# Will this change to a Trainium2 kernel pass its check?

The kernel runs 3 model parts in a row (olmo, olmoed, whisper) on the 8 cores of one Trainium2 chip. It is written with Tile and Bass and kept as a source tree under src/, which a build step joins into one file. The check builds it, runs it in the instruction-level simulator with the race detector on, and compares the outputs with a reference. The source before the change passes.

## The change

~~~diff
--- a/src/common/constants.py
+++ b/src/common/constants.py
@@ -1,10 +1,18 @@
-from src.common.isa import ALU, BF, CORES, F32, P
+from src.common.isa import ALU, CORES, F32, P
 NEG = -(2.0**100)
 def select(g, t, pattern, mult, *, base=0, keep=ALU.not_equal, fill=1.0):
     g.affine_select(out=t, in_=t, compare_op=keep, fill=fill, base=base, pattern=pattern, channel_multiplier=mult)
 def selector(g, t, rows, fill=1.0):
+    g.memset(t, 0.0)
     for r in range(CORES):
         select(g, t, [[-1, rows]], 1, base=-rows * r, fill=fill)
+def diagonal(g, t, fill=1.0):
+    g.memset(t, 0.0)
+    select(g, t, [[-1, t.shape[1]]], 1, fill=fill)
+def triangle(g, t, inside, outside, *, lower=True, strict=False):
+    sign = 1 if lower else -1
+    g.memset(t, inside)
+    select(g, t, [[-sign, t.shape[1]]], sign, keep=ALU.is_gt if strict else ALU.is_ge, fill=outside)
 class Constants:
     def __init__(self, nc, area):
         self.nc = nc
@@ -17,12 +25,10 @@
     def build(self):
         g = self.nc.gpsimd
         self.nc.vector.memset(self.zeros[:], 0.0)
-        g.memset(self.ident[:], 0.0)
-        select(g, self.ident[:], [[-1, P]], 1)
+        diagonal(g, self.ident[:])
         g.memset(self.ones[:], 1.0)
         g.memset(self.spread[:], 0.0)
         select(g, self.spread[:], [[-1, 8], [1, P]], -8)
         g.tensor_copy(self.ident_f[:], self.ident[:])
-        g.memset(self.causal[:], 0.0)
-        select(g, self.causal[:], [[-1, P]], 1, keep=ALU.is_ge, fill=NEG)
+        triangle(g, self.causal[:], 0.0, NEG)
 
--- a/src/common/handover.py
+++ b/src/common/handover.py
@@ -7,6 +7,8 @@
     die, w = CORES // 2, halves.shape[2]
     add = lambda m: k.nc.vector.tensor_tensor(out=x[:, w * m : w * (m + 1)], in0=halves[:, m], in1=halves[:, die + m], op=ALU.add)
     return [add(m) for m in range(die)][0]
+def store_slots(k, out, slots):
+    store(k, out.rearrange("(r t) (b c) -> (t b) r c", r=CORES, b=8), slots)
 def store(k, out, rows, queue=None):
     (queue or k.nc.scalar).dma_start(out=out, in_=rows)
 
--- a/src/common/isa.py
+++ b/src/common/isa.py
@@ -11,4 +11,7 @@
 CHIP = [list(range(CORES))]
 ALL8 = ("core_a", "core_b", "hbm")
 PAIRS = ("core_a", "core_b")
+def shards(columns="", rows="", vectors="", axes=ALL8):
+    cuts = ((columns, (None, axes)), (rows, (axes, None)), (vectors, (axes,)))
+    return {name: cut for names, cut in cuts for name in names.split()}
 
--- a/src/common/order.py
+++ b/src/common/order.py
@@ -19,7 +19,7 @@
         engine.wait_ge(self.sems[hop], self.count[hop] if count is None else count)
 class Fill:
     def __init__(self):
-        self.units = []
+        self.units, self.late = [], []
     def add(self, fn, *args):
         self.units.append((fn, args))
     def emit(self, n):
@@ -28,6 +28,13 @@
             fn(*args)
     def drain(self):
         self.emit(len(self.units))
+        self.flush()
+    def later(self, fn, *args, **how):
+        self.late.append((fn, args, how))
+    def flush(self):
+        while self.late:
+            fn, args, how = self.late.pop(0)
+            fn(*args, **how)
 def apart(k, a, b, why):
     k.tc.declare_no_dep(a.ins, b.ins, reason=why)
 
--- /dev/null
+++ b/src/common/place.py
@@ -0,0 +1,28 @@
+import concourse.bass as bass
+from src.common.isa import AF, ALU, F32
+def own(k, n):
+    return bass.ds(k.pid * n, n)
+def of_member(k, n, team):
+    return bass.ds(k.pid % team * n, n)
+def of_team(k, n, team):
+    return bass.ds(k.pid // team * n, n)
+class Side:
+    def __init__(self, k, area):
+        nc, one_bits = k.nc, 0x3F800000
+        self.v = nc.vector
+        one, self.second, self.first = (k.tile(n, [128, 1], F32, area) for n in ("one", "second", "first"))
+        nc.vector.memset(one[:], 1.0)
+        nc.scalar.activation(self.second[:], one[:], AF.Copy, scale=nc.scalar.to_reg((k.pid & 1) * one_bits))
+        nc.vector.tensor_scalar(self.first[:], self.second[:], -1.0, 1.0, ALU.mult, ALU.add)
+    def choose(self, out, first, second):
+        n = out.shape[0]
+        self.v.tensor_scalar(out, second, self.second[0:n, :], None, ALU.mult)
+        self.v.scalar_tensor_tensor(out, first, self.first[0:n, :], out, ALU.mult, ALU.add)
+    def keep_on_first(self, out, src, factor):
+        self.v.tensor_scalar(out, src, self.first[0 : out.shape[0], :], factor, ALU.mult, ALU.mult)
+    def clear_on_second(self, t, rows, tmp):
+        n = t.shape[0]
+        self.v.tensor_scalar(tmp, rows, self.second[0:n, :], -1.0, ALU.mult, ALU.mult)
+        self.v.tensor_scalar(tmp, tmp, 1.0, None, ALU.add)
+        self.v.tensor_scalar(t, t, tmp, None, ALU.mult)
+
--- a/src/common/products.py
+++ b/src/common/products.py
@@ -1,3 +1,4 @@
+from src.common.isa import F32, P
 def contract(k, out, lhsT, rhs, steps, first=True, last=True, **how):
     steps = list(steps)
     for n, i in enumerate(steps):
@@ -5,15 +6,29 @@
 def copies(k, letters):
     engine = {"A": k.nc.scalar.copy, "D": k.nc.vector.tensor_copy}
     return [engine[c] for c in letters]
+def column_blocks(k, out, width, letters, bank, product):
+    for n, copy in enumerate(copies(k, letters)):
+        ps, cols = bank(n), slice(width * n, width * (n + 1))
+        product(ps[:], cols)
+        copy(out[:, cols], ps[:])
 def transposes(k, ps, blocks, ident=None):
     for j, block in enumerate(blocks):
         k.nc.tensor.transpose(ps[:, j], block, k.c.ident[:] if ident is None else ident)
 def identity_products(k, ps, blocks, first=True, last=True):
     for j, block in enumerate(blocks):
         k.nc.tensor.matmul(ps[:, j], block, k.c.ident[:], start=first and j == 0, stop=last, skip_group_check=True)
-def column_blocks(k, out, width, letters, bank, product):
-    for n, copy in enumerate(copies(k, letters)):
-        ps, cols = bank(n), slice(width * n, width * (n + 1))
-        product(ps[:], cols)
-        copy(out[:, cols], ps[:])
+def row_on_all(k, ps, row, start=True, stop=True):
+    k.nc.tensor.matmul(ps, k.c.ones[0:1, :], row, start=start, stop=stop)
+def spread_rows(k, ps, rows):
+    for j in range(8):
+        k.nc.tensor.matmul(ps, k.c.spread[:, j], rows[:, j], start=j == 0, stop=j == 7, skip_group_check=True)
+def keep_warm(k, n, bank, cols=512):
+    if n:
+        ps = k.bank(bank, [P, 512], F32, "warm")
+        for _ in range(n):
+            k.nc.tensor.matmul(ps[:, 0:cols], k.c.zeros[:, 0:P], k.c.zeros[:, 0:cols], start=True, stop=True)
+def keep_warm_in(k, n, ps):
+    rhs = k.c.zeros[:].rearrange("p (a b) -> p a b", a=4)
+    for _ in range(n):
+        k.nc.tensor.matmul(ps, k.c.zeros[:, 0:P], rhs, start=False, stop=False, skip_group_check=True)
 
--- a/src/common/rope.py
+++ b/src/common/rope.py
@@ -1,5 +1,5 @@
-from src.common.isa import ALU, F32, P
-from src.common.spread import spread_rows
+from src.common.isa import ALU, P
+from src.common.products import spread_rows
 from src.common.stream import Load
 HALF = 64
 def angle_load(k, area, tiles, at=None):
--- a/src/common/spread.py
+++ /dev/null
@@ -1,6 +0,0 @@
-def row_on_all(k, ps, row, start=True, stop=True):
-    k.nc.tensor.matmul(ps, k.c.ones[0:1, :], row, start=start, stop=stop)
-def spread_rows(k, ps, rows):
-    for j in range(8):
-        k.nc.tensor.matmul(ps, k.c.spread[:, j], rows[:, j], start=j == 0, stop=j == 7, skip_group_check=True)
-
--- a/src/common/warm.py
+++ /dev/null
@@ -1,10 +0,0 @@
-from src.common.isa import F32, P
-def keep_warm(k, n, bank, cols=512):
-    if n:
-        ps = k.bank(bank, [P, 512], F32, "warm")
-        for _ in range(n):
-            k.nc.tensor.matmul(ps[:, 0:cols], k.c.zeros[:, 0:P], k.c.zeros[:, 0:cols], start=True, stop=True)
-def keep_warm_in(k, n, ps):
-    for _ in range(n):
-        k.nc.tensor.matmul(ps, k.c.zeros[:, 0:P], k.c.zeros[:].rearrange("p (a b) -> p a b", a=4), start=False, stop=False, skip_group_check=True)
-
--- a/src/olmo/config.py
+++ b/src/olmo/config.py
@@ -1,4 +1,4 @@
-from src.common.isa import ALL8, CORES, P
+from src.common.isa import CORES, P, shards
 T = 256
 NT = T // P
 D = 2048
@@ -16,10 +16,5 @@
 def tokens(i):
     return slice(i * P, (i + 1) * P)
 def input_shard_spec():
-    columns, rows, own = (None, ALL8), (ALL8, None), (ALL8,)
-    return {
-        **dict.fromkeys(("w_q", "w_k", "w_v", "w_o", "w_gate", "w_up"), columns),
-        "w_down": rows,
-        **dict.fromkeys(("g_qn", "g_kn", "g_a2"), own),
-    }
+    return shards("w_q w_k w_v w_o w_gate w_up", "w_down", "g_qn g_kn g_a2")
 
--- a/src/olmo/constants.py
+++ b/src/olmo/constants.py
@@ -1,13 +1,12 @@
 from src.common.constants import select, selector
 from src.common.isa import ALU, CORES, F32, P
-from src.common.spread import row_on_all
+from src.common.products import row_on_all
 from src.olmo.config import CW
 def first_constants(k):
     g = k.nc.gpsimd
     g.memset(k.tile("rep8", [8, P], area="const")[:], 0.0)
     select(g, k.rep8[:], [[0, 16], [-1, 8]], 1)
-    g.memset(k.tile("sel4", [4 * CORES, 4], F32, "const")[:], 0.0)
-    selector(g, k.sel4[:], 4)
+    selector(g, k.tile("sel4", [4 * CORES, 4], F32, "const")[:], 4)
 def late_constants(k):
     g = k.nc.gpsimd
     g.memset(k.tile("blk", [P, P], F32, "const")[:], 1.0)
--- a/src/olmo/loads.py
+++ b/src/olmo/loads.py
@@ -1,5 +1,5 @@
-import concourse.bass as bass
 from src.common.isa import P
+from src.common.place import own
 from src.common.rope import angle_load
 from src.common.stream import Load, as_row
 from src.olmo.config import CW, D, E, F, KT, NT, TOK
@@ -37,6 +37,6 @@
     src = k.ins["w_down"].rearrange("(k p) n -> p k n", p=P)
     k.down_loads = [Load((t, src[:, 2 * q : 2 * q + 2, :])) for q, t in enumerate(k.wd)]
 def load_own_rows(k):
-    rows = k.ins["x"].rearrange("(i r) d -> r i d", i=NT)[bass.ds(k.pid * TOK, TOK), :, :]
+    rows = k.ins["x"].rearrange("(i r) d -> r i d", i=NT)[own(k, TOK), :, :]
     k.stream.now(k.tile("xown", [P, NT, CW])[:], rows.rearrange("t i (b c) -> (t b) i c", b=8), k.nc.scalar)
 
--- a/src/olmo/stages.py
+++ b/src/olmo/stages.py
@@ -1,7 +1,7 @@
 from src.common.handover import rows_to_all
 from src.common.isa import F32, P
+from src.common.products import keep_warm, keep_warm_in
 from src.common.rope import spread_angles
-from src.common.warm import keep_warm, keep_warm_in
 from src.olmo.attention import (
     exps, heads_T, maxima, open_scores, probabilities, probs_T, qk_scales, scale_keys, scale_queries, scores, send_mix, softmax_tiles,
 )
--- a/src/olmoed/attention.py
+++ b/src/olmoed/attention.py
@@ -1,10 +1,9 @@
 from src.common.isa import AF, ALU, BF, F32
 from src.common.constants import NEG
 from src.common.norms import inv_rms, send_sums, sum_squares
-from src.common.products import transposes
+from src.common.products import row_on_all, transposes
 from src.common.rope import HALF, rotate, spread_angles, tables
 from src.common.softmax import exponents, normalize
-from src.common.spread import row_on_all
 from src.olmoed.config import DC, EPS, HD, HL, SCORE_SCALE, T
 TURNS = [T, 4 * HL, HALF]
 def rotation_tables(k):
--- a/src/olmoed/config.py
+++ b/src/olmoed/config.py
@@ -1,4 +1,4 @@
-from src.common.isa import ALL8, CORES
+from src.common.isa import ALL8, CORES, shards
 T = 128
 D = 2048
 DC = D // CORES
@@ -17,12 +17,9 @@
 SCORE_SCALE = 0.088388348
 STEP = 7
 def input_shard_spec():
-    columns, experts = (None, ALL8), (ALL8, None, None)
     return {
-        **dict.fromkeys(("w_q", "w_k", "w_v"), columns),
-        **dict.fromkeys(("g_qn", "g_kn"), (ALL8,)),
-        **dict.fromkeys(("w_gate", "w_up"), experts),
-        "w_o": (ALL8, None),
+        **shards("w_q w_k w_v", "w_o", "g_qn g_kn"),
+        **dict.fromkeys(("w_gate", "w_up"), (ALL8, None, None)),
         "w_down": ("core_a", None, ("core_b", "hbm")),
     }
 def bcast_mid(ap, n):
--- a/src/olmoed/constants.py
+++ b/src/olmoed/constants.py
@@ -1,25 +1,22 @@
-import concourse.bass as bass
-from src.common.constants import select, selector
-from src.common.isa import ALU, CORES, F32
-from src.common.spread import spread_rows
+from src.common.constants import diagonal, selector, triangle
+from src.common.isa import CORES, F32
+from src.common.place import of_team, own
+from src.common.products import spread_rows
 from src.olmoed.config import CAP, D, KT, STEP, T, TEAM, TR, X, XC, XT
 def constants(k):
-    nc, g = k.nc, k.nc.gpsimd
-    g.memset(k.tile("half_ident", [128, 128], area="const")[:], 0.0)
-    select(g, k.half_ident[:], [[-1, 128]], 1, fill=0.5)
-    g.memset(k.tile("before", [128, 128], area="const")[:], 1.0)
-    select(g, k.before[:], [[1, 128]], -1, keep=ALU.is_gt, fill=0.0)
+    g = k.nc.gpsimd
+    diagonal(g, k.tile("half_ident", [128, 128], area="const")[:], 0.5)
+    triangle(g, k.tile("before", [128, 128], area="const")[:], 1.0, 0.0, lower=False, strict=True)
     g.iota(
         k.tile("iota", [128, CAP], F32, "const")[:], pattern=[[1, CAP]], base=0, channel_multiplier=0,
         allow_small_or_imprecise_dtypes=True,
     )
-    g.memset(k.tile("statsel", [2 * CORES, 2], F32, "const")[:], 0.0)
-    selector(g, k.statsel[:], 2, fill=1.0 / D)
+    selector(g, k.tile("statsel", [2 * CORES, 2], F32, "const")[:], 2, fill=1.0 / D)
     g.tensor_copy(k.tile("all_k", [2 * CORES, T], F32, "const")[:], k.statsel[:, 1:2].to_broadcast([2 * CORES, T]))
     g.memset(k.tile("rowsel", [128, TR, STEP], area="const")[:], 0.0)
     selector(g, k.rowsel[:, :, 0], TR)
     g.memset(k.tile("own", [128, TR, STEP], area="const")[:], 0.0)
-    nc.scalar.copy(out=k.own[:, :, 0:1], in_=k.c.ident[:, bass.ds(k.pid * TR, TR)].unsqueeze(2))
+    k.nc.scalar.copy(out=k.own[:, :, 0:1], in_=k.c.ident[:, own(k, TR)].unsqueeze(2))
 def spread_input_gain(k):
     ps = k.turn([128, KT])
     spread_rows(k, ps[:], k.g_a_rows[:])
@@ -35,6 +32,6 @@
     every = k.tile("gates_all", [T, X], F32, "early2")
     k.nc.vector.tensor_copy(out=every[:], in_=ps[:])
     k.tile("gates", [T, XT + XC], F32, "slots")
-    for cols, first, n in ((k.gates[:, 0:XT], k.pid // TEAM * XT, XT), (k.gates[:, XT:], k.pid * XC, XC)):
-        k.nc.scalar.copy(out=cols, in_=every[:, bass.ds(first, n)])
+    for out, at in ((k.gates[:, 0:XT], of_team(k, XT, TEAM)), (k.gates[:, XT:], own(k, XC))):
+        k.nc.scalar.copy(out=out, in_=every[:, at])
 
--- a/src/olmoed/experts.py
+++ b/src/olmoed/experts.py
@@ -1,9 +1,8 @@
-import concourse.bass as bass
 from src.common.isa import AF, ALU, BF, F32
 from src.common.norms import inv_rms, sum_squares
 from src.common.order import Pipeline
-from src.common.products import copies, transposes
-from src.common.warm import keep_warm
+from src.common.place import of_member
+from src.common.products import copies, keep_warm, transposes
 from src.olmoed.config import CAP, D, DT, EPS, F, T, TEAM, XC, bcast_mid
 from src.olmoed.plan import WARM
 def gathered(k, n, i, rhs, ps):
@@ -27,7 +26,7 @@
     sum_squares(k, k.rstd2[:], k.x2[:], k.tile("sq_junk2", [T, D], area="late")[:])
     inv_rms(k, k.rstd2[:], k.rstd2[:], EPS, 1.0 / D)
     nc.scalar.preload_act_table_set("silu_and_others")
-    nc.scalar.copy(out=k.tile("x2_cols", [T, DT], area="late")[:], in_=k.x2[:, bass.ds(k.pid % TEAM * DT, DT)])
+    nc.scalar.copy(out=k.tile("x2_cols", [T, DT], area="late")[:], in_=k.x2[:, of_member(k, DT, TEAM)])
 def gate_up_half(k, c, wait=0):
     for n, (ps, name) in enumerate(((k.ps_g, "w_gate"), (k.ps_u, "w_up"))):
         if n:
@@ -61,6 +60,6 @@
         copy(out=k.hidT[:, 2 * n : 2 * n + 2], in_=ps[:])
 def exchange_hidden(k):
     src = k.hidT[:].rearrange("p k c -> p (k c)")
-    k.nc.scalar.copy(out=k.hid_all[:, bass.ds(k.pid % TEAM, 1)], in_=src.unsqueeze(1))
+    k.nc.scalar.copy(out=k.hid_all[:, of_member(k, 1, TEAM)], in_=src.unsqueeze(1))
     k.ex.to_team(k.hid_all, src, "hidden", TEAM)
 
--- a/src/olmoed/overflow.py
+++ b/src/olmoed/overflow.py
@@ -1,7 +1,7 @@
-import concourse.bass as bass
 from src.common.exchange import GATHER
 from src.common.isa import AF, ALU, BF, F32
 from src.common.norms import inv_rms, sum_squares
+from src.common.place import of_team
 from src.common.products import contract, transposes
 from src.common.stream import by_partition
 from src.olmoed.config import CAP, D, DT, EPS, F, KT, T, TEAM, XC, XT, bcast_mid
@@ -26,7 +26,7 @@
         with k.ex.phase(OVERFLOW, shared):
             k.ex.swap(k.over_every[:], hidT[:].rearrange("p k t -> p (k t)"), "over", repeat=GATHER)
         k.nc.scalar.copy(
-            out=team[:].rearrange("p r k t -> p r (k t)"), in_=k.over_every[:, bass.ds(k.pid // TEAM * TEAM, TEAM)]
+            out=team[:].rearrange("p r k t -> p r (k t)"), in_=k.over_every[:, of_team(k, TEAM, TEAM)]
         )
         for r in range(TEAM):
             w = stage[r % 2][:, 0:4]
--- a/src/olmoed/stages.py
+++ b/src/olmoed/stages.py
@@ -1,11 +1,10 @@
 from src.common.isa import F32
-from src.common.warm import keep_warm
+from src.common.products import keep_warm
 from src.olmoed.attention import (
     attend, norm_factors, raw_scores, rotation_tables, row_sum, send_row_sums, turn_heads, value_rows,
 )
 from src.olmoed.config import DC, F, T
 from src.olmoed.constants import spread_expert_gain, spread_gates, spread_input_gain
-from src.olmoed.down import down
 from src.olmoed.experts import exchange_hidden, gate_up_half, gather_tokens, hidden, token_rms
 from src.olmoed.loads import down_loads, gate_up_loads
 from src.olmoed.outproj import send_partial_rows, send_residual_rows
--- a/src/schedule.py
+++ b/src/schedule.py
@@ -1,8 +1,8 @@
-from src.common.handover import add_halves, store, sums_to_all
+from src.common.handover import add_halves, store, store_slots, sums_to_all
 from src.common.isa import P
 from src.olmo import plan as olmo_plan
 from src.olmo import stages as olmo
-from src.olmo.config import D, TOK
+from src.olmo.config import D
 from src.olmoed import loads as olmoed_loads
 from src.olmoed import plan as olmoed_plan
 from src.olmoed import stages as olmoed
@@ -50,7 +50,7 @@
     b.stream([*olmoed_loads.gate_up_loads(b, 0, ("w_gate", "w_up")), *olmoed_loads.gate_up_loads(b, 1, ("w_gate",))])
     olmoed.attention(b)
     store(a, a.out[0:P, :], b.x[:])
-    store(a, a.out[P:, :].rearrange("(r t) (b c) -> (t b) r c", t=TOK, b=8), a.out_all)
+    store_slots(a, a.out[P:, :], a.out_all)
     olmoed.finished_rows(b)
 def experts_of_second(b, c):
     olmoed.experts(b)
--- a/src/whisper/config.py
+++ b/src/whisper/config.py
@@ -1,4 +1,4 @@
-from src.common.isa import ALL8, PAIRS
+from src.common.isa import PAIRS, shards
 T = 96
 D = 1280
 KT = 10
@@ -12,11 +12,9 @@
 EPS = 1e-5
 PAD = 32
 def input_shard_spec():
-    spec = {"mem": ("hbm", None), "w_down": (ALL8, None), "b_down": (ALL8,), "w_up": (None, ALL8), "b_up": (ALL8,)}
-    for n in ("o", "co"):
-        spec |= {"w_" + n: (None, ALL8), "b_" + n: (ALL8,)}
-    for n in ("q", "k", "v", "cq", "ck", "cv"):
-        spec |= {"w_" + n: (None, PAIRS), "b_" + n: (PAIRS,)}
-    del spec["b_cv"]
-    return spec
+    return {
+        **shards("w_o w_co w_up", "w_down", "b_o b_co b_up b_down"),
+        **shards("w_q w_k w_v w_cq w_ck w_cv", "", "b_q b_k b_v b_cq b_ck", PAIRS),
+        "mem": ("hbm", None),
+    }
 
--- a/src/whisper/cross_attn.py
+++ b/src/whisper/cross_attn.py
@@ -1,8 +1,7 @@
 from src.common.exchange import GATHER
 from src.common.isa import ALU, AX, F32
-from src.common.products import contract
+from src.common.products import contract, keep_warm
 from src.common.softmax import exponents, inverse_ln, row_max
-from src.common.warm import keep_warm
 from src.whisper.config import COLS, GH, HALF, KT, NKT, PAIR_AT, T
 from src.whisper.layernorm import READY, residual_payload
 from src.whisper.plan import PLAN
--- a/src/whisper/cross_kv.py
+++ b/src/whisper/cross_kv.py
@@ -6,26 +6,22 @@
 from src.whisper.vectors import vbias_columns
 class CrossKV:
     def __init__(self, k):
-        self.k, self.late, self.n, self.keys_done, self.tiles = k, [], 0, False, 0
+        self.k, self.fill, self.n, self.keys_done, self.tiles = k, k.fill, 0, False, 0
         self.memT = k.tile("memT", [128, KT, KEYS], area="later")
         self.KTp = k.tile("KTp", [128, 3, KEYS], area="later")
         k.nc.gpsimd.memset(self.KTp[0:64, 2, :], 0.0)
         unit = {"T": self.mem_tiles, "K": self.keys, "H": self.last_head_keys, "V": self.values}
         for what in PLAN["kv_order"].split():
-            k.fill.add(unit[what[0]], int(what[1]), int(what[2:] or 0))
-        k.fill.add(self.flush)
+            self.fill.add(unit[what[0]], int(what[1]), int(what[2:] or 0))
     def need_keys(self):
         while not self.keys_done:
-            self.k.fill.emit(1)
-        self.flush()
+            self.fill.emit(1)
+        self.fill.flush()
     def need_values(self, t):
         while self.tiles <= t:
-            self.k.fill.emit(1)
-        if self.late and self.tiles == t + 1:
-            self.flush()
-    def flush(self):
-        while self.late:
-            self.late.pop(0)()
+            self.fill.emit(1)
+        if self.tiles == t + 1:
+            self.fill.flush()
     def frames(self, half):
         return slice(384 * half, 384 * half + 384)
     def mem_tiles(self, t, half):
@@ -33,13 +29,13 @@
         at = f"k{(2 * t + half) % 3}" if t < 3 else f"S{t % 2}{'ab'[half]}"
         ps = k.bank(at, [128, 5, 128], BF, "memT_ps")
         transposes(k, ps, [k.mem_raw[t][:, 5 * half + i::KT] for i in range(5)])
-        self.flush()
-        dst, [copy] = self.memT[:, 5 * half:5 * half + 5, 128 * t:128 * t + 128], copies(k, "DA"[half])
-        self.late.append(lambda: copy(dst, ps[:]))
+        self.fill.flush()
+        [copy] = copies(k, "DA"[half])
+        self.fill.later(copy, self.memT[:, 5 * half:5 * half + 5, 128 * t:128 * t + 128], ps[:])
     def keys(self, half, i):
         k, nc, frames = self.k, self.k.nc, self.frames(half)
         if i == 0:
-            self.flush()
+            self.fill.flush()
             self.kp = [k.bank((("k0", "k1"), ("k2", "t0"))[half][p], name="k_ps") for p in range(2)]
         for p, ps in enumerate(self.kp):
             nc.tensor.matmul(ps[:, 0:384], k.w_ck[:, i, 128 * p:128 * p + 128], self.memT[:, i, frames], start=(i == 0), stop=(i == KT - 1))
@@ -47,7 +43,7 @@
             if half == 0:
                 vbias_columns(k, "t0")
             for p, ps in enumerate(self.kp):
-                self.late.append(lambda p=p, ps=ps: nc.scalar.activation(self.KTp[:, p, frames], ps[:, 0:384], AF.Identity, bias=k.vb[:, p:p + 1]))
+                self.fill.later(nc.scalar.activation, self.KTp[:, p, frames], ps[:, 0:384], AF.Identity, bias=k.vb[:, p:p + 1])
     def last_head_keys(self, first, _):
         k, nc = self.k, self.k.nc
         if first == 0:
@@ -59,12 +55,12 @@
             self.keys_done = True
             for half in range(2):
                 rows = slice(64 * half, 64 * half + 64)
-                self.late.append(lambda half=half, rows=rows, ps=self.k4: nc.scalar.activation(
-                    self.KTp[64:128, 2, self.frames(half)], ps[rows, 0:384], AF.Identity, bias=k.vb[rows, 2:3]))
+                dst = self.KTp[64:128, 2, self.frames(half)]
+                self.fill.later(nc.scalar.activation, dst, self.k4[rows, 0:384], AF.Identity, bias=k.vb[rows, 2:3])
     def values(self, t, part):
         k = self.k
         if part == 0:
-            self.flush()
+            self.fill.flush()
             self.n += 1
             self.vp = k.bank(f"k{self.n % 2}", name="v_ps")
         ps, steps = self.vp, range(5 * part, 5 * part + 5)
@@ -72,7 +68,7 @@
         if part == 1:
             self.tiles += 1
             [copy] = copies(k, PLAN["v_evac"][t])
-            self.late.append(lambda: self.store_values(copy, t, ps))
+            self.fill.later(self.store_values, copy, t, ps)
     def store_values(self, copy, t, ps):
         evac = copy(self.k.Vaug[:, t, :, 0:64], ps[:, 0:320].rearrange("p (h d) -> p h d", h=GH))
         apart(self.k, evac, self.k.ones_fill[t], "values and ones are alternating columns, which Tile takes as one span")
--- a/src/whisper/layernorm.py
+++ b/src/whisper/layernorm.py
@@ -1,7 +1,6 @@
 from src.common.isa import AF, ALU, BF, F32
 from src.common.norms import inv_rms
-from src.common.products import transposes
-from src.common.warm import keep_warm
+from src.common.products import keep_warm, transposes
 from src.whisper.config import COLS, D, EPS, KT, PAD, T
 from src.whisper.masks import build_perm
 from src.whisper.plan import PLAN
--- a/src/whisper/masks.py
+++ b/src/whisper/masks.py
@@ -1,13 +1,11 @@
-import concourse.bass as bass
-from src.common.constants import NEG, select
-from src.common.isa import AF, ALU, F32
+from src.common.constants import NEG, select, triangle
+from src.common.isa import ALU, F32
+from src.common.place import own
 from src.whisper.config import COLS, GH, HALF, NKT, PAD, T
 def masks_on_pool(k):
     g = k.nc.gpsimd
-    g.memset(k.tile("maskq", [HALF, T], area="const")[:], 0.0)
-    select(g, k.maskq[:, 0:HALF], [[-1, HALF]], 1, keep=ALU.is_ge, fill=NEG)
-    g.memset(k.tile("maskk", [T, HALF], area="const")[:], 0.0)
-    select(g, k.maskk[:], [[1, HALF]], -1, keep=ALU.is_ge, fill=NEG)
+    g.tensor_copy(k.tile("maskq", [HALF, T], area="const")[:, 0:HALF], k.c.causal[0:HALF, 0:HALF])
+    triangle(g, k.tile("maskk", [T, HALF], area="const")[:], 0.0, NEG, lower=False)
     g.memset(k.tile("low", [T, 1], F32, "const")[:], 0.0)
     select(g, k.low[:], [[0, 1]], -1, base=HALF - 1, keep=ALU.is_ge)
     g.tensor_scalar(k.tile("nident", [T, T], area="const")[:], k.c.ident[0:T, 0:T], -1.0, None, ALU.mult)
@@ -21,26 +19,14 @@
     k.QB = k.QBf[:, 0:6 * T].rearrange("p (a s t) -> p a s t", a=3, s=2)
     k.tile("Vaug", [128, NKT, GH, 128], area="later")
     k.ones_fill = [g.memset(k.Vaug[:, t, :, 64:128], 1.0) for t in range(NKT)]
-def core_parity(k):
-    nc, one_bits = k.nc, 0x3F800000
-    one, beta, alpha = (k.tile(n, [128, 1], F32, "const") for n in ("one", "beta", "alpha"))
-    nc.vector.memset(one[:], 1.0)
-    nc.scalar.activation(beta[:], one[:], AF.Copy, scale=nc.scalar.to_reg((k.pid & 1) * one_bits))
-    nc.vector.tensor_scalar(alpha[:], beta[:], -1.0, 1.0, ALU.mult, ALU.add)
 def finish_masks(k):
-    v = k.nc.vector
-    v.tensor_scalar(k.maskq[:, HALF:T], k.c.ones[0:HALF, 0:HALF], k.alpha[0:HALF, :], NEG, ALU.mult, ALU.mult)
-    keep = k.tile("keep", [T, 1], F32, "const")
-    v.tensor_scalar(keep[:], k.low[:], k.beta[0:T, :], -1.0, ALU.mult, ALU.mult)
-    v.tensor_scalar(keep[:], keep[:], 1.0, None, ALU.add)
-    v.tensor_scalar(k.maskk[:], k.maskk[:], keep[:], None, ALU.mult)
+    k.side.keep_on_first(k.maskq[:, HALF:T], k.c.ones[0:HALF, 0:HALF], NEG)
+    k.side.clear_on_second(k.maskk[:], k.low[:], k.tile("keep", [T, 1], F32, "const")[:])
 def build_perm(k):
-    v = k.nc.vector
-    swap, perm = k.tile("swap", [T, T], area="const"), k.tile("perm", [T, T], area="const")
-    v.tensor_copy(swap[:, 0:HALF], k.c.ident[0:T, HALF:T])
-    v.tensor_copy(swap[:, HALF:T], k.c.ident[0:T, 0:HALF])
-    v.tensor_scalar(perm[:], swap[:], k.beta[0:T, :], None, ALU.mult)
-    v.scalar_tensor_tensor(perm[:], k.c.ident[0:T, 0:T], k.alpha[0:T, :], perm[:], ALU.mult, ALU.add)
+    swap, ident = k.tile("swap", [T, T], area="const"), k.c.ident
+    k.nc.vector.tensor_copy(swap[:, 0:HALF], ident[0:T, HALF:T])
+    k.nc.vector.tensor_copy(swap[:, HALF:T], ident[0:T, 0:HALF])
+    k.side.choose(k.tile("perm", [T, T], area="const")[:], ident[0:T, 0:T], swap[:])
 def copy_x_own(k):
-    k.nc.scalar.copy(k.tile("x_own", [T, COLS], area="act")[:], k.x[0:T, bass.ds(k.pid * COLS, COLS)])
+    k.nc.scalar.copy(k.tile("x_own", [T, COLS], area="act")[:], k.x[0:T, own(k, COLS)])
 
--- a/src/whisper/mlp.py
+++ b/src/whisper/mlp.py
@@ -1,6 +1,5 @@
 from src.common.isa import AF, ALU
-from src.common.products import contract, copies
-from src.common.warm import keep_warm
+from src.common.products import contract, copies, keep_warm
 from src.whisper.config import COLS, KT, PAD, T
 from src.whisper.layernorm import READY
 from src.whisper.plan import PLAN
--- a/src/whisper/self_attn.py
+++ b/src/whisper/self_attn.py
@@ -1,5 +1,5 @@
 from src.common.exchange import GATHER
-from src.common.isa import ALU, AX, F32
+from src.common.isa import ALU, F32
 from src.common.products import contract
 from src.common.softmax import exponents, inverse_ln, row_max
 from src.whisper.config import COLS, GH, HALF, KT, PAIR_AT, T
--- a/src/whisper/stages.py
+++ b/src/whisper/stages.py
@@ -1,11 +1,12 @@
 from src.common.order import Fill
-from src.common.warm import keep_warm
+from src.common.place import Side
+from src.common.products import keep_warm
 from src.whisper.config import HALF, T
 from src.whisper.cross_attn import cross_attention, cross_maxima, cross_output, cross_queries
 from src.whisper.cross_kv import CrossKV
 from src.whisper.layernorm import ln_gathered, ln_input
 from src.whisper.loads import down_loads, query_loads, value_loads
-from src.whisper.masks import copy_x_own, core_parity, fills_on_pool, finish_masks
+from src.whisper.masks import copy_x_own, fills_on_pool, finish_masks
 from src.whisper.mlp import mlp
 from src.whisper.plan import PHASE, PLAN
 from src.whisper.self_attn import project_qkv, self_attention, self_output
@@ -20,7 +21,7 @@
 def start(k):
     k.fill, k.gates = Fill(), {}
     k.nc.scalar.preload_act_table_set("natural_log_exp_and_others")
-    core_parity(k)
+    k.side = Side(k, "const")
     copy_x_own(k)
     fills_on_pool(k)
     keep_warm(k, PLAN["warm0"], "S1")
--- a/src/whisper/vectors.py
+++ b/src/whisper/vectors.py
@@ -1,6 +1,5 @@
 from src.common.isa import BF, F32
-from src.common.products import transposes
-from src.common.spread import row_on_all
+from src.common.products import row_on_all, transposes
 from src.common.stream import as_row
 from src.whisper.config import COLS, D, KT
 ROWS = {"b_k": 320, "b_q": 320, "b_v": 320, "b_o": COLS, "b_co": COLS, "b_down": COLS, "b_cq": 320}
~~~

## Review

The diff drops the closing flush unit from CrossKV and moves the deferred copies into Fill. The question is where every Fill method and CrossKV method is called in src/, and which call now delivers the last deferred PSUM copy.

~~~text
$ grep -rnE 'fill\.|Fill\(|\.drain\(|\.flush\(|need_keys|need_values|\.late\b|CrossKV|kv_order|v_evac' src
src/whisper/cross_attn.py:18:    k.fill.emit(PLAN["cq"])
src/whisper/cross_attn.py:24:    k.kv.need_keys()
src/whisper/cross_attn.py:36:        k.fill.emit(PLAN["per_pair"])
src/whisper/cross_attn.py:72:        k.kv.need_values(t)
src/whisper/cross_attn.py:78:        k.fill.emit(1)
src/whisper/cross_attn.py:89:    k.fill.drain()
src/whisper/stages.py:5:from src.whisper.cross_kv import CrossKV
src/whisper/stages.py:21:    k.fill, k.gates = Fill(), {}
src/whisper/stages.py:27:    k.kv = CrossKV(k)
src/whisper/stages.py:36:    k.fill.emit(PLAN["e1"])
src/whisper/stages.py:38:    k.fill.emit(PLAN["e2"])
src/whisper/cross_kv.py:7:class CrossKV:
src/whisper/cross_kv.py:9:        self.k, self.late, self.n, self.keys_done, self.tiles = k, [], 0, False, 0
src/whisper/cross_kv.py:14:        for what in PLAN["kv_order"].split():
src/whisper/cross_kv.py:15:            k.fill.add(unit[what[0]], int(what[1]), int(what[2:] or 0))
src/whisper/cross_kv.py:16:        k.fill.add(self.flush)
src/whisper/cross_kv.py:17:    def need_keys(self):
src/whisper/cross_kv.py:19:            self.k.fill.emit(1)
src/whisper/cross_kv.py:20:        self.flush()
src/whisper/cross_kv.py:21:    def need_values(self, t):
src/whisper/cross_kv.py:23:            self.k.fill.emit(1)
src/whisper/cross_kv.py:24:        if self.late and self.tiles == t + 1:
src/whisper/cross_kv.py:25:            self.flush()
src/whisper/cross_kv.py:27:        while self.late:
src/whisper/cross_kv.py:28:            self.late.pop(0)()
src/whisper/cross_kv.py:36:        self.flush()
src/whisper/cross_kv.py:38:        self.late.append(lambda: copy(dst, ps[:]))
src/whisper/cross_kv.py:42:            self.flush()
src/whisper/cross_kv.py:50:                self.late.append(lambda p=p, ps=ps: nc.scalar.activation(self.KTp[:, p, frames], ps[:, 0:384], AF.Identity, bias=k.vb[:, p:p + 1]))
src/whisper/cross_kv.py:62:                self.late.append(lambda half=half, rows=rows, ps=self.k4: nc.scalar.activation(
src/whisper/cross_kv.py:67:            self.flush()
src/whisper/cross_kv.py:74:            [copy] = copies(k, PLAN["v_evac"][t])
src/whisper/cross_kv.py:75:            self.late.append(lambda: self.store_values(copy, t, ps))
src/whisper/plan.py:36:    "kv_order": "T00 T01 T10 T11 T20 T21 K00 T30 K01 T31 K02 K03 T40 K04 T41 K05 K06 T50 K07 T51 K08 K09 "
src/whisper/plan.py:39:    "v_evac": "AAADDD",
src/whisper/layernorm.py:26:        k.fill.emit(PLAN["ln_c"])
src/olmo/final.py:20:    k.nc.vector.tensor_tensor(out=k.late[:, 2 + i, :], in0=y, in1=k.gm[:], op=ALU.mult)
src/olmo/final.py:22:    st, t = k.fs[i], k.late[:, 2 + i, :]
src/olmo/final.py:26:    k.nc.vector.scalar_tensor_tensor(out=out, in0=t, scalar=st[:, 1:2], in1=k.late[:, i, :], op0=ALU.mult, op1=ALU.add)
src/olmo/oproj.py:48:    k.nc.vector.scalar_tensor_tensor(out=k.late[:, i, :], in0=yo[:, 0:YC].bitcast(BF), scalar=ss[:], in1=k.xown[:, i, :], op0=ALU.mult, op1=ALU.add)
~~~

Outside cross_kv.py the grep places emit in cross_attn.py 18, 36, 78, stages.py 36, 38 and layernorm.py 26, drain in cross_attn.py 89, need_keys in line 24 and need_values in line 72; cross_kv.py itself calls add in lines 15, 16 and emit in lines 19, 23. Hazard one: a value bank k0 or k1 reused before its deferred copy. The question is in which order lines 12 to 91 of cross_attn.py consume units, and which banks they take.

~~~text
$ cat -n src/whisper/cross_attn.py | sed -n '12,91p'
12	    qps = k.bank("S0a", name="q_ps")
13	    for p, at in enumerate(PAIR_AT):
14	        nc.tensor.matmul(qps[:, T * p:T * p + T], k.row["b_cq"][:, at:at + 128], k.c.ones[0:1, 0:T], start=(p == 0), stop=False, skip_group_check=True)
15	    for n, i in enumerate(READY):
16	        for p, at in enumerate(PAIR_AT):
17	            nc.tensor.matmul(qps[:, T * p:T * p + T], k.w_cq[:, i, at:at + 128], hT[:, i, :], start=False, stop=(n == KT - 1), skip_group_check=True)
18	    k.fill.emit(PLAN["cq"])
19	    q3 = qps[:, 0:3 * T].rearrange("p (a t) -> p a t", a=3)
20	    nc.scalar.mul(QB[64:128, :, 1, :], q3[64:128, :, :], 0.125)
21	    nc.vector.tensor_scalar(QB[0:64, 0:2, 0, :], q3[0:64, 0:2, :], 0.125, None, ALU.mult)
22	def cross_maxima(k):
23	    nc, KTp = k.nc, k.kv.KTp
24	    k.kv.need_keys()
25	    mloc = k.tile("mloc", [T, GH], F32, "act")
26	    for p in range(3):
27	        heads = (0, 1) if p < 2 else (1,)
28	        S = {s: k.bank(f"S{s}", [128, 2, 512], name="sc_ps") for s in heads}
29	        for n in range(2):
30	            for s in heads:
31	                at, rows = T * (2 * p + s), slice(64 * s, 64 * s + 64)
32	                nc.tensor.matmul(S[s][:, n, 0:384], k.QBf[rows, at:at + 128], KTp[rows, p, 384 * n:384 * n + 384], start=True, stop=True)
33	        for s in heads:
34	            h = min(2 * p + s, GH - 1)
35	            row_max(k, mloc[:, h:h + 1], S[s][0:T, :, 0:384], AX.XY, negate=False)
36	        k.fill.emit(PLAN["per_pair"])
37	    swapped = [(k.mrec[0:HALF, :], mloc[HALF:T, :]), (k.mrec[HALF:T, :], mloc[0:HALF, :])]
38	    k.ex.to_pair(swapped, "maxima", [k.mrec[:]])
39	    k.tile("mb", [T, GH], area="const")
40	    k.gates["maxima"] = nc.vector.tensor_copy(k.mb[:], mloc[:])
41	    return diagonals(k, k.nident[:], k.mb, "diag_c")
42	def diagonals(k, ident, x, name):
43	    d, shape = k.tile(name, [T, GH, T], area="act"), [T, GH, T]
44	    k.nc.vector.tensor_tensor(d[:], ident.unsqueeze(1).to_broadcast(shape), x[:].unsqueeze(2).to_broadcast(shape), ALU.mult)
45	    return d
46	def rescale(k):
47	    v = k.nc.vector
48	    theirs, top, a = k.tile("mb_r", [T, GH], area="const"), k.tile("top", [T, GH], F32, "const"), k.tile("a", [T, GH], F32, "const")
49	    v.tensor_copy(theirs[:], k.mrec[:])
50	    v.tensor_tensor(top[:], k.mb[:], theirs[:], ALU.max)
51	    v.tensor_tensor(top[:], k.mb[:], top[:], ALU.subtract)
52	    exponents(k, a[:], top[:])
53	    d = diagonals(k, k.c.ident[0:T, 0:T], a, "diag_a")
54	    ps = k.bank("t0", name="a_ps")
55	    k.nc.tensor.matmul(ps[:, 0:480], k.c.ones[0:T, :], d[:].rearrange("q h t -> q (h t)"), start=True, stop=True)
56	    A = k.tile("A", [128, GH, T], F32, "act_c")
57	    k.nc.scalar.copy(A[:], ps[:, 0:480].rearrange("p (h t) -> p h t", h=GH))
58	    return A
59	def weigh_frames(k, diag):
60	    nc, QB, KTp = k.nc, k.QB, k.kv.KTp
61	    pT = k.tile("pT_c", [128, NKT, GH * T], area="act_c")
62	    ol = k.bank("k2", name="ol_ps")
63	    dg = diag[:].rearrange("q h t -> q (h t)")
64	    def scores(t):
65	        st = k.bank(("S0a", "S0b", "S1a", "S1b")[t % 4], name="st_ps")
66	        nc.tensor.matmul(st[:, 0:480], k.c.ones[0:T, :], dg, start=True, stop=False)
67	        for p in range(3):
68	            cols, q = slice(2 * T * p, min(2 * T * (p + 1), 5 * T)), QB[:, p, p // 2:, :].rearrange("d s t -> d (s t)")
69	            nc.tensor.matmul(st[:, cols], KTp[:, p, 128 * t:128 * t + 128], q, start=False, stop=(p == 2))
70	        exponents(k, pT[:, t, :], st[:, 0:480])
71	    def weighted(t):
72	        k.kv.need_values(t)
73	        for h in range(GH):
74	            nc.tensor.matmul(ol[:, T * h:T * h + T], k.Vaug[:, t, h, :], pT[:, t, T * h:T * h + T],
75	                             start=(t == 0 and h == 0), stop=(t == NKT - 1 and h == GH - 1), skip_group_check=True)
76	    for t in range(NKT):
77	        scores(t)
78	        k.fill.emit(1)
79	        if t >= 2:
80	            weighted(t - 2)
81	        if t == PLAN["rescale_at"]:
82	            A = rescale(k)
83	    weighted(NKT - 2)
84	    weighted(NKT - 1)
85	    return ol[:, 0:480].rearrange("p (h t) -> p h t", h=GH), A
86	def cross_attention(k, diag):
87	    v = k.nc.vector
88	    o5, A = weigh_frames(k, diag)
89	    k.fill.drain()
90	    oth, own = k.tile("oth", [128, GH, HALF], area="act"), k.tile("own", [128, GH, HALF], F32, "act")
91	    v.tensor_tensor(oth[:], o5[:, :, HALF:T], A[:, :, HALF:T], ALU.mult)
~~~

The same grep shows kv_order starting on plan.py line 36 and continuing past line 36, with v_evac on line 39. The question is how many units kv_order holds, in what order the V units end, and what values cq, per_pair, ln_c, e1 and e2 have, since these decide how many units remain when attention starts.

~~~text
$ cat -n src/whisper/plan.py | sed -n '1,60p'
1	from src.common.arena import Span
2	from src.common.exchange import Phase
3	from src.common.isa import F32
4	from src.whisper.config import COLS, GH, HALF, PAD, T
5	AREAS = {
6	    "early": Span("mid", 0, 64),
7	    "later": Span("low"),
8	    "act": Span("turn", 12),
9	    "act_m": Span("turn", 0, 12),
10	    "x": Span("rest", 0, 4),
11	    "const": Span("rest", 4, 4),
12	    "act_c": Span("rest", 8, 14),
13	    "recv": Span("rest", 22),
14	}
15	EARLY = ("w_k", "w_v", "w_q", "w_ck", "w_cq", "w_o")
16	BANK = {"k0": 0, "k1": 1, "k2": 2, "t0": 3, "S0": 4, "S0a": 4, "S0b": 5, "S1": 6, "S1a": 6, "S1b": 7}
17	PHASE = Phase(
18	    "recv",
19	    {
20	        **{name: ([128, n * (8 * HALF + PAD)],) for name, n in (("recs_f", 3), ("recmA", 1), ("recmB", 2))},
21	        "rec1": ([T, 8, 86], F32),
22	        "mrec": ([T, GH], F32),
23	        "orec": ([128, GH, HALF],),
24	        "rec2": ([T, 8, 86], F32),
25	        "recd0": ([T, 8, COLS // 2],),
26	        "recd1": ([T, 8, COLS // 2],),
27	        "recf": ([T, 8, COLS],),
28	    },
29	    sets=("mix", "x1", "maxima", "outputs", "mixA", "mixB", "x2", "down0", "down1", "rows"),
30	)
31	PLAN = {
32	    "warm0": 6, "warm_a": 3, "qkvw": 4, "e3w": 14, "e4w": 17, "e5w": 2, "ln_m": 4,
33	    "e1": 14, "e2": 18, "ln_c": 3, "cq": 2, "per_pair": 2,
34	    "rescale_at": 5,
35	    "piece": 1280,
36	    "kv_order": "T00 T01 T10 T11 T20 T21 K00 T30 K01 T31 K02 K03 T40 K04 T41 K05 K06 T50 K07 T51 K08 K09 "
37	                "K10 K11 K12 K13 K14 K15 K16 K17 K18 K19 H0 H2 H4 H6 H8 "
38	                "V00 V01 V10 V11 V20 V21 V30 V31 V40 V41 V50 V51",
39	    "v_evac": "AAADDD",
40	}
~~~

kv_order holds 12 T, 20 K, 5 H and 12 V units, 49; if layernorm emits once, 14+18+3+2 finish at H8, 3 times 2 plus six single units end at V51, and line 84 flushes. The second hazard is maskq copied from k.c.causal, now without a zeroed half. What area and builder has causal, in constants.py?

~~~text
$ cat -n src/common/constants.py | sed -n '1,30p'
1	from src.common.isa import ALU, BF, CORES, F32, P
2	NEG = -(2.0**100)
3	def select(g, t, pattern, mult, *, base=0, keep=ALU.not_equal, fill=1.0):
4	    g.affine_select(out=t, in_=t, compare_op=keep, fill=fill, base=base, pattern=pattern, channel_multiplier=mult)
5	def selector(g, t, rows, fill=1.0):
6	    for r in range(CORES):
7	        select(g, t, [[-1, rows]], 1, base=-rows * r, fill=fill)
8	class Constants:
9	    def __init__(self, nc, area):
10	        self.nc = nc
11	        self.ident = area.tile("ident", [P, P])
12	        self.zeros = area.tile("zeros", [P, 512])
13	        self.ones = area.tile("ones", [P, P])
14	        self.spread = area.tile("spread", [16, 8, P])
15	        self.causal = area.tile("causal", [P, P])
16	        self.ident_f = area.tile("ident_f", [P, P], F32)
17	    def build(self):
18	        g = self.nc.gpsimd
19	        self.nc.vector.memset(self.zeros[:], 0.0)
20	        g.memset(self.ident[:], 0.0)
21	        select(g, self.ident[:], [[-1, P]], 1)
22	        g.memset(self.ones[:], 1.0)
23	        g.memset(self.spread[:], 0.0)
24	        select(g, self.spread[:], [[-1, 8], [1, P]], -8)
25	        g.tensor_copy(self.ident_f[:], self.ident[:])
26	        g.memset(self.causal[:], 0.0)
27	        select(g, self.causal[:], [[-1, P]], 1, keep=ALU.is_ge, fill=NEG)
~~~

The diff copies maskq from k.c.causal and passes the new tile names first and second, beside the old name one, to k.tile. The question is where src/ sets, builds and reads causal, the maskq tile, the Constants object, and where names such as beta, alpha or k.first, k.second, k.one appear beside the diff's own lines.

~~~text
$ grep -rnE 'causal|maskq|Constants\(|\.c = |\.c\.build|constants\(|\.(alpha|beta|first|second|one|side)\b|"(one|first|second|alpha|beta)"|selector\(|masks_on_pool|fills_on_pool' src
src/olmoed/constants.py:6:def constants(k):
src/olmoed/constants.py:17:    selector(g, k.statsel[:], 2, fill=1.0 / D)
src/olmoed/constants.py:20:    selector(g, k.rowsel[:, :, 0], TR)
src/olmoed/attention.py:49:            out=s[:, h], in0=s[:, h], in1=k.c.causal[:], scale=SCORE_SCALE, scalar=4 * NEG, op0=ALU.add, op1=ALU.max, accum_out=top[:, at]
src/whisper/stages.py:8:from src.whisper.masks import copy_x_own, core_parity, fills_on_pool, finish_masks
src/whisper/stages.py:25:    fills_on_pool(k)
src/whisper/masks.py:5:def masks_on_pool(k):
src/whisper/masks.py:7:    g.memset(k.tile("maskq", [HALF, T], area="const")[:], 0.0)
src/whisper/masks.py:8:    select(g, k.maskq[:, 0:HALF], [[-1, HALF]], 1, keep=ALU.is_ge, fill=NEG)
src/whisper/masks.py:14:def fills_on_pool(k):
src/whisper/masks.py:26:    one, beta, alpha = (k.tile(n, [128, 1], F32, "const") for n in ("one", "beta", "alpha"))
src/whisper/masks.py:32:    v.tensor_scalar(k.maskq[:, HALF:T], k.c.ones[0:HALF, 0:HALF], k.alpha[0:HALF, :], NEG, ALU.mult, ALU.mult)
src/whisper/masks.py:34:    v.tensor_scalar(keep[:], k.low[:], k.beta[0:T, :], -1.0, ALU.mult, ALU.mult)
src/whisper/masks.py:42:    v.tensor_scalar(perm[:], swap[:], k.beta[0:T, :], None, ALU.mult)
src/whisper/masks.py:43:    v.scalar_tensor_tensor(perm[:], k.c.ident[0:T, 0:T], k.alpha[0:T, :], perm[:], ALU.mult, ALU.add)
src/whisper/self_attn.py:36:    nc.tensor.matmul(s5[:], ident[0:HALF, 0:HALF], k.maskq[:].unsqueeze(1).to_broadcast([HALF, GH, T]), start=True, stop=False)
src/schedule.py:15:from src.whisper.masks import masks_on_pool
src/schedule.py:42:    olmoed_constants(b)
src/schedule.py:57:    masks_on_pool(c)
src/common/constants.py:5:def selector(g, t, rows, fill=1.0):
src/common/constants.py:15:        self.causal = area.tile("causal", [P, P])
src/common/constants.py:26:        g.memset(self.causal[:], 0.0)
src/common/constants.py:27:        select(g, self.causal[:], [[-1, P]], 1, keep=ALU.is_ge, fill=NEG)
src/common/program.py:10:        self.constants = Constants(tc.nc, self.arena.areas("all", {"const": Span("const", 0, 4.5)})["const"])
src/olmo/stages.py:22:    k.c.build()
src/olmo/stages.py:23:    first_constants(k)
src/olmo/stages.py:97:    late_constants(k)
src/olmo/constants.py:5:def first_constants(k):
src/olmo/constants.py:10:    selector(g, k.sel4[:], 4)
src/olmo/constants.py:11:def late_constants(k):
src/olmo/attention.py:27:        k.nc.tensor.matmul(ps[:, i * P :], k.c.ident[:], k.c.causal[:], start=True, stop=False, skip_group_check=True)
~~~

causal is a 128 by 128 tile in the constant area of program.py line 10, built 0 on and below the diagonal and NEG above, as maskq's half was, so values agree if it lives on. The question is what start runs, and what runs between fills and layernorm, in stages.py.

~~~text
$ cat -n src/whisper/stages.py | sed -n '1,70p'
1	from src.common.order import Fill
2	from src.common.warm import keep_warm
3	from src.whisper.config import HALF, T
4	from src.whisper.cross_attn import cross_attention, cross_maxima, cross_output, cross_queries
5	from src.whisper.cross_kv import CrossKV
6	from src.whisper.layernorm import ln_gathered, ln_input
7	from src.whisper.loads import down_loads, query_loads, value_loads
8	from src.whisper.masks import copy_x_own, core_parity, fills_on_pool, finish_masks
9	from src.whisper.mlp import mlp
10	from src.whisper.plan import PHASE, PLAN
11	from src.whisper.self_attn import project_qkv, self_attention, self_output
12	def receive_buffers(k):
13	    shared = PHASE.tiles(k)
14	    for t, n in ((k.recs_f, 3), (k.recmA, 1), (k.recmB, 2)):
15	        k.nc.gpsimd.memset(t[:, 8 * n * HALF:], 0.0)
16	    k.recs = k.recs_f[:, 0:24 * HALF].rearrange("p (r c) -> p r c", r=8)
17	    k.recd = (k.recd0[:], k.recd1[:])
18	    k.nc.vector.memset(k.recf[:], 0.0)
19	    return shared
20	def start(k):
21	    k.fill, k.gates = Fill(), {}
22	    k.nc.scalar.preload_act_table_set("natural_log_exp_and_others")
23	    core_parity(k)
24	    copy_x_own(k)
25	    fills_on_pool(k)
26	    keep_warm(k, PLAN["warm0"], "S1")
27	    k.kv = CrossKV(k)
28	def self_attention_half(k):
29	    hT = ln_input(k)
30	    keep_warm(k, PLAN["warm_a"], "S1")
31	    finish_masks(k)
32	    qkv = project_qkv(k, hT)
33	    keep_warm(k, PLAN["qkvw"], "S1", 256)
34	    self_attention(k, *qkv)
35	    k.stream(query_loads(k), behind=k.gates["mix"])
36	    k.fill.emit(PLAN["e1"])
37	    self_output(k)
38	    k.fill.emit(PLAN["e2"])
39	def cross_attention_half(k):
40	    hT = ln_gathered(k, k.rec1, k.gb_c, k.perm[:], "c")
41	    k.stream(value_loads(k), behind=k.gates["ln_c"])
42	    cross_queries(k, hT)
43	    diag = cross_maxima(k)
44	    k.stream(down_loads(k), behind=k.gates["maxima"])
45	    cross_attention(k, diag)
46	    cross_output(k)
47	def last_half(k):
48	    mlp(k, ln_gathered(k, k.rec2, k.gb_m, k.c.ident[0:T, 0:T], "m"))
~~~

The cross_kv.py hunks turn the lambdas of the T, K and H units, which sliced the bank and, for K and H, KTp and k.vb when run, into arguments sliced when queued; store_values still slices when run. The question is which unit slices what, in which unit order, and whether a bank of the same name is taken again before its deferred copy, in the cross_kv.py lines before the change.

~~~text
$ cat -n src/whisper/cross_kv.py | sed -n '1,80p'
1	from src.common.isa import AF, BF
2	from src.common.order import apart
3	from src.common.products import contract, copies, transposes
4	from src.whisper.config import GH, KEYS, KT
5	from src.whisper.plan import PLAN
6	from src.whisper.vectors import vbias_columns
7	class CrossKV:
8	    def __init__(self, k):
9	        self.k, self.late, self.n, self.keys_done, self.tiles = k, [], 0, False, 0
10	        self.memT = k.tile("memT", [128, KT, KEYS], area="later")
11	        self.KTp = k.tile("KTp", [128, 3, KEYS], area="later")
12	        k.nc.gpsimd.memset(self.KTp[0:64, 2, :], 0.0)
13	        unit = {"T": self.mem_tiles, "K": self.keys, "H": self.last_head_keys, "V": self.values}
14	        for what in PLAN["kv_order"].split():
15	            k.fill.add(unit[what[0]], int(what[1]), int(what[2:] or 0))
16	        k.fill.add(self.flush)
17	    def need_keys(self):
18	        while not self.keys_done:
19	            self.k.fill.emit(1)
20	        self.flush()
21	    def need_values(self, t):
22	        while self.tiles <= t:
23	            self.k.fill.emit(1)
24	        if self.late and self.tiles == t + 1:
25	            self.flush()
26	    def flush(self):
27	        while self.late:
28	            self.late.pop(0)()
29	    def frames(self, half):
30	        return slice(384 * half, 384 * half + 384)
31	    def mem_tiles(self, t, half):
32	        k = self.k
33	        at = f"k{(2 * t + half) % 3}" if t < 3 else f"S{t % 2}{'ab'[half]}"
34	        ps = k.bank(at, [128, 5, 128], BF, "memT_ps")
35	        transposes(k, ps, [k.mem_raw[t][:, 5 * half + i::KT] for i in range(5)])
36	        self.flush()
37	        dst, [copy] = self.memT[:, 5 * half:5 * half + 5, 128 * t:128 * t + 128], copies(k, "DA"[half])
38	        self.late.append(lambda: copy(dst, ps[:]))
39	    def keys(self, half, i):
40	        k, nc, frames = self.k, self.k.nc, self.frames(half)
41	        if i == 0:
42	            self.flush()
43	            self.kp = [k.bank((("k0", "k1"), ("k2", "t0"))[half][p], name="k_ps") for p in range(2)]
44	        for p, ps in enumerate(self.kp):
45	            nc.tensor.matmul(ps[:, 0:384], k.w_ck[:, i, 128 * p:128 * p + 128], self.memT[:, i, frames], start=(i == 0), stop=(i == KT - 1))
46	        if i == KT - 1:
47	            if half == 0:
48	                vbias_columns(k, "t0")
49	            for p, ps in enumerate(self.kp):
50	                self.late.append(lambda p=p, ps=ps: nc.scalar.activation(self.KTp[:, p, frames], ps[:, 0:384], AF.Identity, bias=k.vb[:, p:p + 1]))
51	    def last_head_keys(self, first, _):
52	        k, nc = self.k, self.k.nc
53	        if first == 0:
54	            self.k4 = k.bank("k0", name="k4_ps")
55	        for i in (first, first + 1):
56	            for half in range(2):
57	                nc.tensor.matmul(self.k4[64 * half:64 * half + 64, 0:384], k.w_ck[:, i, 256:320], self.memT[:, i, self.frames(half)], start=(i == 0), stop=(i == KT - 1))
58	        if first == KT - 2:
59	            self.keys_done = True
60	            for half in range(2):
61	                rows = slice(64 * half, 64 * half + 64)
62	                self.late.append(lambda half=half, rows=rows, ps=self.k4: nc.scalar.activation(
63	                    self.KTp[64:128, 2, self.frames(half)], ps[rows, 0:384], AF.Identity, bias=k.vb[rows, 2:3]))
64	    def values(self, t, part):
65	        k = self.k
66	        if part == 0:
67	            self.flush()
68	            self.n += 1
69	            self.vp = k.bank(f"k{self.n % 2}", name="v_ps")
70	        ps, steps = self.vp, range(5 * part, 5 * part + 5)
71	        contract(k, ps[:, 0:320], lambda i: self.memT[:, i, 128 * t:128 * t + 128], lambda i: k.w_cv[:, i, :], steps, part == 0, part == 1)
72	        if part == 1:
73	            self.tiles += 1
74	            [copy] = copies(k, PLAN["v_evac"][t])
75	            self.late.append(lambda: self.store_values(copy, t, ps))
76	    def store_values(self, copy, t, ps):
77	        evac = copy(self.k.Vaug[:, t, :, 0:64], ps[:, 0:320].rearrange("p (h d) -> p h d", h=GH))
78	        apart(self.k, evac, self.k.ones_fill[t], "values and ones are alternating columns, which Tile takes as one span")
~~~

Those lines show that vbias_columns precedes the eager k.vb slice in K09, and, beside the diff, that the flush calls in the T, K and V units, need_keys and need_values keep their places, while the closing flush unit gives way to a flush in drain. Third hazard: a dropped import still used, or a module still importing the deleted spread.py or warm.py. The question is whether any such use stands outside the diff's edited lines, and where vb is set.

~~~text
$ grep -rnE 'rope.py.*F32|common\.(spread|warm)|\bAX\b|\bbass\.|ALL8|TOK\b|olmoed\.down|olmoed\.stages|"vb"|\bout_all\b|\bpid\b =|def (down|tile|bank)\b' src
src/olmoed/stages.py:2:from src.common.warm import keep_warm
src/olmoed/stages.py:8:from src.olmoed.down import down
src/olmoed/down.py:6:def down(k):
src/olmoed/experts.py:6:from src.common.warm import keep_warm
src/olmoed/experts.py:30:    nc.scalar.copy(out=k.tile("x2_cols", [T, DT], area="late")[:], in_=k.x2[:, bass.ds(k.pid % TEAM * DT, DT)])
src/olmoed/experts.py:64:    k.nc.scalar.copy(out=k.hid_all[:, bass.ds(k.pid % TEAM, 1)], in_=src.unsqueeze(1))
src/olmoed/routing.py:1:from src.common.isa import ALU, AX, BF, F32, I32
src/olmoed/routing.py:32:    nc.vector.tensor_reduce(out=count[:], in_=ps[:].rearrange("o (j x) -> o x j", j=8), axis=AX.X, op=ALU.add)
src/olmoed/routing.py:33:    nc.vector.tensor_reduce(out=k.tile("top_count", [1, 1], I32, "slots")[:], in_=count[:], axis=AX.X, op=ALU.max)
src/olmoed/config.py:1:from src.common.isa import ALL8, CORES
src/olmoed/config.py:20:    columns, experts = (None, ALL8), (ALL8, None, None)
src/olmoed/config.py:23:        **dict.fromkeys(("g_qn", "g_kn"), (ALL8,)),
src/olmoed/config.py:25:        "w_o": (ALL8, None),
src/olmoed/overflow.py:29:            out=team[:].rearrange("p r k t -> p r (k t)"), in_=k.over_every[:, bass.ds(k.pid // TEAM * TEAM, TEAM)]
src/olmoed/constants.py:4:from src.common.spread import spread_rows
src/olmoed/constants.py:22:    nc.scalar.copy(out=k.own[:, :, 0:1], in_=k.c.ident[:, bass.ds(k.pid * TR, TR)].unsqueeze(2))
src/olmoed/constants.py:39:        k.nc.scalar.copy(out=cols, in_=every[:, bass.ds(first, n)])
src/olmoed/attention.py:7:from src.common.spread import row_on_all
src/whisper/cross_attn.py:2:from src.common.isa import ALU, AX, F32
src/whisper/cross_attn.py:5:from src.common.warm import keep_warm
src/whisper/cross_attn.py:35:            row_max(k, mloc[:, h:h + 1], S[s][0:T, :, 0:384], AX.XY, negate=False)
src/whisper/stages.py:2:from src.common.warm import keep_warm
src/whisper/masks.py:45:    k.nc.scalar.copy(k.tile("x_own", [T, COLS], area="act")[:], k.x[0:T, bass.ds(k.pid * COLS, COLS)])
src/whisper/config.py:1:from src.common.isa import ALL8, PAIRS
src/whisper/config.py:15:    spec = {"mem": ("hbm", None), "w_down": (ALL8, None), "b_down": (ALL8,), "w_up": (None, ALL8), "b_up": (ALL8,)}
src/whisper/config.py:17:        spec |= {"w_" + n: (None, ALL8), "b_" + n: (ALL8,)}
src/whisper/mlp.py:3:from src.common.warm import keep_warm
src/whisper/vectors.py:3:from src.common.spread import row_on_all
src/whisper/vectors.py:39:    k.nc.vector.tensor_copy(k.tile("vb", [128, 8], F32, "const")[:], ps[:, 0:8])
src/whisper/self_attn.py:2:from src.common.isa import ALU, AX, F32
src/whisper/layernorm.py:4:from src.common.warm import keep_warm
src/schedule.py:5:from src.olmo.config import D, TOK
src/schedule.py:10:from src.olmoed.down import down
src/schedule.py:53:    store(a, a.out[P:, :].rearrange("(r t) (b c) -> (t b) r c", t=TOK, b=8), a.out_all)
src/common/isa.py:6:AX = mybir.AxisListType
src/common/isa.py:8:PSUM = bass.MemoryType.PSUM
src/common/isa.py:12:ALL8 = ("core_a", "core_b", "hbm")
src/common/arena.py:26:    def tile(self, name, shape, dtype=BF, at=None):
src/common/arena.py:46:    def bank(self, i, shape, dtype=F32, name="ps"):
src/common/arena.py:51:    def tile(self, at, shape, dtype=F32, name="ps"):
(64 lines in all)
~~~

That result bears on the deleted modules and on imports such as bass, AX, ALL8 and TOK. The question is how src/build.py joins the modules, whether by namespaces or flat renames, since new top-level names own, shards, store_slots, diagonal and Side could meet local names such as own in cross_attn.py line 90.

~~~text
$ grep -rnE . src/build.py
1:"""Joins the modules under src/ into the graded kernel file: python src/build.py [output file].
3:The modules import each other as usual, by full path: "from src.common.arena import place", "from src.common import arena".
4:The walk starts at src/main.py. In the joined file each module's top-level names get the module's path as a prefix, so two
5:modules may use the same name. Not supported: "import *", imports of src modules inside a function, look-ups of a
6:module's names by string (globals(), getattr on a module), assignments to another module's names.
7:"""
8:import ast
9:import json
10:import sys
11:from pathlib import Path
13:SRC = Path(__file__).resolve().parent
14:NAME = (SRC / "NAME").read_text().strip()
15:FUNCS = (ast.FunctionDef, ast.AsyncFunctionDef, ast.Lambda)
16:COMPS = (ast.ListComp, ast.SetComp, ast.DictComp, ast.GeneratorExp)
19:def path_of(module):
20:    return SRC.parent / (module.replace(".", "/") + ".py")
23:def bound(nodes):
24:    """Names that these statements bind in their own scope."""
25:    out, todo = set(), list(nodes)
26:    while todo:
27:        n = todo.pop()
28:        if isinstance(n, (ast.FunctionDef, ast.AsyncFunctionDef, ast.ClassDef)):
29:            out.add(n.name)
30:        elif isinstance(n, (ast.Import, ast.ImportFrom)):
31:            out |= {(a.asname or a.name).split(".")[0] for a in n.names}
32:        elif isinstance(n, COMPS):
33:            todo += [x for x in ast.walk(n) if isinstance(x, ast.NamedExpr)]
34:        elif not isinstance(n, ast.Lambda):
35:            if isinstance(n, ast.Name) and not isinstance(n.ctx, ast.Load):
36:                out.add(n.id)
37:            if isinstance(n, (ast.ExceptHandler, ast.MatchAs, ast.MatchStar)) and n.name:
38:                out.add(n.name)
39:            todo += ast.iter_child_nodes(n)
40:    return out
43:class Module:
44:    def __init__(self, name):
45:        self.name, self.text = name, path_of(name).read_text()
46:        self.tree = ast.parse(self.text, str(path_of(name)))
47:        self.prefix = "" if name == "src.main" else name.removeprefix("src.").replace(".", "_") + "__"
48:        self.names, self.modules, self.drop, self.edits, self.strong, self.futures = {}, {}, [], [], set(), []
(182 lines in all)
~~~

build.py prefixes top-level names per module, so own cannot meet another module's own; no import named by the grep is missed, though 24 of 64 lines stayed unprinted. The open question is maskq's columns HALF to T, which lose their Pool memset: how does arena.py, line 26 on, place tiles?

~~~text
$ cat -n src/common/arena.py | sed -n '1,75p'
1	from itertools import combinations, cycle
2	from typing import NamedTuple
3	from concourse import mybir
4	from src.common.isa import BF, F32, PSUM
5	KIB = 1024
6	ZONES = {"low": (0, 64), "mid": (64, 32), "high": (96, 32), "turn": (128, 32), "const": (160, 8), "rest": (168, 39.75)}
7	BANK_BYTES = 2048
8	class Span(NamedTuple):
9	    zone: str
10	    lo: float = 0
11	    size: float | None = None
12	    over: tuple = ()
13	    def range(self):
14	        start, whole = ZONES[self.zone]
15	        first = int((start + self.lo) * KIB)
16	        return first, first + int((whole - self.lo if self.size is None else self.size) * KIB)
17	def check_areas(layer, spans):
18	    for m, n in combinations(spans, 2):
19	        (a, b), (c, d) = spans[m].range(), spans[n].range()
20	        assert b <= c or d <= a or m in spans[n].over or n in spans[m].over, f"{layer}: areas {m} and {n} share bytes"
21	class Area:
22	    def __init__(self, pool, name, span):
23	        self.pool, self.name, self.places = pool, name, {}
24	        self.lo, self.hi = span.range()
25	        self.next = self.lo
26	    def tile(self, name, shape, dtype=BF, at=None):
27	        size = mybir.dt.size(dtype)
28	        for n in shape[1:]:
29	            size *= n
30	        size = -(-size // 32) * 32
31	        if at is not None:
32	            offset = self.lo + int(at * KIB)
33	        else:
34	            offset, room = self.places.setdefault(name, (self.next, size))
35	            assert size <= room, f"{name}: the first tile of this name was smaller"
36	            self.next = max(self.next, offset + room)
37	        assert self.lo <= offset and offset + size <= self.hi, f"{name}: area {self.name} is {offset + size - self.hi} bytes too small"
38	        return self.pool.tile(shape, dtype, name=name, tag=f"{name}_{offset}", offset=offset)
39	class Arena:
40	    def __init__(self, tc, stack):
41	        self.sbuf = stack.enter_context(tc.tile_pool(name="arena", bufs=1))
42	        self.psum = stack.enter_context(tc.tile_pool(name="banks", bufs=1, space=PSUM))
43	    def areas(self, layer, spans):
44	        check_areas(layer, spans)
45	        return {name: Area(self.sbuf, f"{layer}.{name}", span) for name, span in spans.items()}
46	    def bank(self, i, shape, dtype=F32, name="ps"):
47	        return self.psum.tile(shape, dtype, name=f"{name}_b{i}", tag=f"{name}_b{i}", offset=BANK_BYTES * i)
48	class Banks:
49	    def __init__(self, arena, names, turn):
50	        self.arena, self.names, self.turn = arena, names, cycle(turn)
51	    def tile(self, at, shape, dtype=F32, name="ps"):
52	        return self.arena.bank(self.names.get(at, at), shape, dtype, name)
53	    def next(self, shape, dtype=F32):
54	        return self.arena.bank(next(self.turn), shape, dtype)
~~~

arena.py checks overlap inside one layer, so another layer's area could lie over causal, which starts 256+1024+256+2048 = 3584 bytes into the const zone; whisper's areas avoid that zone. The question is whether another layer places a Span there below 4.5, and whether layernorm.py calls emit for ln_c once or under a condition.

~~~text
$ grep -rnE 'Span\(|"ln_c"|k\.ln_|name == "c"|def (ln_|layernorm|attend|masks_on|finish_masks|setattr)|setattr|Program\(|\bpid\b *=|\.pid =|(self|k)\.units' src
src/olmoed/plan.py:6:    "gu0": Span("low"),
src/olmoed/plan.py:7:    "attn": Span("high"),
src/olmoed/plan.py:8:    "gu1": Span("mid", 0, 64, over=("attn",)),
src/olmoed/plan.py:9:    "const": Span("const", 5.75, 2.25),
src/olmoed/plan.py:10:    "early": Span("turn", 0, 20),
src/olmoed/plan.py:11:    "rows": Span("turn", 20, 4.5),
src/olmoed/plan.py:12:    "early2": Span("turn", 24.5),
src/olmoed/plan.py:13:    "hidden": Span("turn", 0, 12, over=("early",)),
src/olmoed/plan.py:14:    "over_a": Span("turn", 12, over=("early", "rows", "early2")),
src/olmoed/plan.py:15:    "tail": Span("turn", 12, over=("early", "rows", "early2", "over_a")),
src/olmoed/plan.py:16:    "x": Span("rest", 0, 4),
src/olmoed/plan.py:17:    "recv": Span("rest", 4, 8.5),
src/olmoed/plan.py:18:    "slots": Span("rest", 12.5, 3.5),
src/olmoed/plan.py:19:    "out": Span("rest", 16, 8),
src/olmoed/plan.py:20:    "over_b": Span("rest", 16, over=("out",)),
src/olmoed/plan.py:21:    "late": Span("rest", 16, over=("out", "over_b")),
src/olmoed/attention.py:41:def attend(k):
src/main.py:15:        program = Program(tc, ins, outs, stack)
src/whisper/stages.py:41:    k.stream(value_loads(k), behind=k.gates["ln_c"])
src/whisper/masks.py:5:def masks_on_pool(k):
src/whisper/masks.py:30:def finish_masks(k):
src/whisper/plan.py:6:    "early": Span("mid", 0, 64),
src/whisper/plan.py:7:    "later": Span("low"),
src/whisper/plan.py:8:    "act": Span("turn", 12),
src/whisper/plan.py:9:    "act_m": Span("turn", 0, 12),
src/whisper/plan.py:10:    "x": Span("rest", 0, 4),
src/whisper/plan.py:11:    "const": Span("rest", 4, 4),
src/whisper/plan.py:12:    "act_c": Span("rest", 8, 14),
src/whisper/plan.py:13:    "recv": Span("rest", 22),
src/whisper/plan.py:33:    "e1": 14, "e2": 18, "ln_c": 3, "cq": 2, "per_pair": 2,
src/whisper/layernorm.py:26:        k.fill.emit(PLAN["ln_c"])
src/whisper/layernorm.py:36:def ln_input(k):
src/whisper/layernorm.py:59:def ln_gathered(k, rec, gb, perm, tag):
src/common/arena.py:8:class Span(NamedTuple):
src/common/order.py:22:        self.units = []
src/common/order.py:24:        self.units.append((fn, args))
src/common/order.py:26:        for _ in range(min(n, len(self.units))):
src/common/order.py:27:            fn, args = self.units.pop(0)
src/common/order.py:30:        self.emit(len(self.units))
src/common/exchange.py:59:                self.cc.remote_dma(slot, slots[:, 0, :], remote_sem=sem, pid=to.pid, routing_id=to.rid, dma_engine_mask=to.mask)
(55 lines in all)
~~~

olmoed's const area starts at 5.75 KiB, clear of causal, but its recv area, rest from 4 for 8.5, lies under whisper's const area, where maskq goes; olmo's spans and ln_c's condition were not among the 40 printed of 55 lines. The question is what schedule.py puts before and after masks_on_pool(c) on line 57.

~~~text
$ cat -n src/schedule.py | sed -n '24,84p'
24	        attention_of_second(a, b, gate)
25	    shared = olmoed_plan.HIDDEN.tiles(b)
26	    overflow(b)
27	    with b.ex.phase(olmoed_plan.HIDDEN, shared):
28	        experts_of_second(b, c)
29	    c.stream(whisper_loads.attention_loads(c), behind=add_halves(b, b.halves, c.x))
30	    store(b, b.out[:, :], c.x[:])
31	    with c.ex.phase(whisper_plan.PHASE, whisper.receive_buffers(c)):
32	        whisper.start(c)
33	        whisper.self_attention_half(c)
34	        whisper.cross_attention_half(c)
35	        whisper.last_half(c)
36	    store(c, c.out[:, :], c.recf[:].rearrange("t r c -> t (r c)"), c.nc.sync)
37	def first_layer(a, b):
38	    olmo.start(a)
39	    olmo.queries_keys_values(a)
40	    olmo.attention(a)
41	    olmo.output_projection(a)
42	    olmoed_constants(b)
43	    b.stream([olmoed_loads.small_load(b), *olmoed_loads.projection_loads(b, ("w_q", "w_k"))])
44	    olmo.hidden(a)
45	    olmo.down_product(a)
46	    olmo.final_rows(a, b.x)
47	def attention_of_second(a, b, gate):
48	    b.w, b.wd = {}, {}
49	    b.stream([*olmoed_loads.projection_loads(b, ("w_v",)), olmoed_loads.out_load(b)], behind=gate)
50	    b.stream([*olmoed_loads.gate_up_loads(b, 0, ("w_gate", "w_up")), *olmoed_loads.gate_up_loads(b, 1, ("w_gate",))])
51	    olmoed.attention(b)
52	    store(a, a.out[0:P, :], b.x[:])
53	    store(a, a.out[P:, :].rearrange("(r t) (b c) -> (t b) r c", t=TOK, b=8), a.out_all)
54	    olmoed.finished_rows(b)
55	def experts_of_second(b, c):
56	    olmoed.experts(b)
57	    masks_on_pool(c)
58	    vector_tiles(c)
59	    c.stream(whisper_loads.first_loads(c))
60	    down(b)
61	    sums_to_all(b, b.y, b.halves)
~~~

schedule.py lines 55 to 57 put masks_on_pool(c) after olmoed.experts(b); line 32 starts whisper later, so maskq's second half is written by finish_masks before self_attention. Open by missing lines: olmo's const Span, ln_c's condition, and Tile's handling of earlier owners.

## Verdict

1. The change moves helpers, shares Fill.later and flush, slices the T, K and H units' deferred operands early, copies half of maskq from causal, and renames beta and alpha to second and first.
2. Deferred copies: plan.py 32-38 gives 49 units. With one ln_c emission, 14+18+3+2 = 37 end at H8, 3*2 reach 43, and six single units reach 49. The old flush unit then waited for drain in line 89. Before and after, need_values(5) in cross_attn.py 84 delivers the last copy. With further emissions, cross_attn.py 54-65 takes t0, k2 and S banks, not the last value bank k0.
3. Early slices: vb exists before K09 queues its activation (cross_kv.py 48-50).
4. maskq: constants.py 26-27 gives causal the same values. Whisper's areas and olmoed's const at 5.75 KiB avoid its bytes. finish_masks writes columns HALF to T (masks.py 32) in stages.py 31, before self_attention in line 34.
5. Bytes below maskq: olmoed's recv shares them. arena.py 26-38 places maskq by name order and size, unchanged. The later first write by the vector engine likely waits through Tile, which was not read.
6. Imports and names: build.py prefixes top-level names by module; the printed uses of dropped names are edited too.
7. Open: ln_c's condition, olmo's const Span, unprinted grep lines and Tile's overlap rule. The heaviest is step 5; it likely holds, so the kernel passes.

Forecast: passes.

## The check

~~~text
tile_stack_olmo_olmoed_whisper.py: 49 modules, 2221 lines
Relative error of output 0 in the simulator: 4.606e-03
Relative error of output 1 in the simulator: 5.825e-03
Relative error of output 2 in the simulator: 6.915e-03
1 passed
~~~

## What the pass rests on

The changed kernel passes, with three outputs compared at relative errors of 4.606e-03 to 6.915e-03. The flush in need_values now delivers the last value copy, while ln_c's condition was left open. The question is whether layernorm.py emits ln_c units once, so that exactly 49 units are gone at line 84 of cross_attn.py.

~~~text
$ cat -n src/whisper/layernorm.py | sed -n '10,75p'
10	def rstd_of(k, mv, tag):
11	    rstd = k.tile("rstd_" + tag, [T, 1], F32, "const")
12	    inv_rms(k, rstd[:], mv[:, 1:2], EPS)
13	    return rstd
14	def transpose_h(k, h, gb, perm, tag):
15	    nc, (gain, bias) = k.nc, gb
16	    flat = k.tile("hT_" + tag, [128, KT * T + PAD], area="act_m" if tag == "m" else "act")
17	    nc.gpsimd.memset(flat[:, KT * T:], 0.0)
18	    hT = flat[:, 0:KT * T].rearrange("p (k t) -> p k t", k=KT)
19	    views = []
20	    for (_, ks), at in zip(EVAC, ("S0a", "S1a", "S0b", "S1b")):
21	        ps = k.bank(at, [128, len(ks), T], BF, f"tr_{tag}{at}")
22	        views.append(ps)
23	        transposes(k, ps, [h[:, i::KT] for i in ks], perm)
24	    if tag == "c":
25	        k.fill.emit(PLAN["ln_c"])
26	    if tag == "m":
27	        keep_warm(k, PLAN["ln_m"], "t0")
28	    for (eng, ks), ps in zip(EVAC, views):
29	        for n, i in enumerate(ks):
30	            if eng == "D":
31	                nc.vector.tensor_scalar(hT[:, i, :], ps[:, n, :], gain[:, i:i + 1], bias[:, i:i + 1], ALU.mult, ALU.add)
32	            else:
33	                nc.scalar.activation(hT[:, i, :], ps[:, n, :], AF.Identity, bias=bias[:, i:i + 1], scale=gain[:, i:i + 1])
34	    return flat, hT
35	def ln_input(k):
36	    v, x = k.nc.vector, k.x[0:T, 0:D]
37	    st, mv = k.tile("st_a", [T, 4, 6], F32, "const"), k.tile("mv_a", [T, 2], F32, "const")
38	    for i in range(4):
39	        v.bn_stats(st[:, i, :], x[:, 320 * i:320 * (i + 1)])
40	    v.bn_aggr(mv[:], st[:])
41	    rstd = rstd_of(k, mv, "a")
42	    build_perm(k)
43	    h = k.tile("h_a", [T, D], area="act")
44	    v.tensor_scalar(h[:], x, mv[:, 0:1], rstd[:], ALU.subtract, ALU.mult)
45	    [gb] = gain_bias_evac(k, "a", gain_bias_rows(k, "a", "k0"))
46	    return transpose_h(k, h, gb, k.perm[:], "a")
47	def residual_payload(k, ps, tag):
48	    pay = k.tile("pay_" + tag, [T, 86], F32, "act_m")
49	    pb = pay[:].bitcast(BF)[:, 0:COLS]
50	    k.nc.vector.tensor_copy(pb, ps)
51	    k.nc.vector.bn_stats(pay[:, 80:86], pb)
52	    return pay
53	def split_residual(k, x, tag):
54	    xb, rest = k.tile("xb_" + tag, [T, COLS], area="act_m"), k.tile("xr_" + tag, [T, COLS], F32, "act_m")
55	    k.nc.gpsimd.tensor_copy(xb[:], x[:])
56	    k.nc.gpsimd.tensor_tensor(rest[:], x[:], xb[:], ALU.subtract)
57	    return xb, rest
58	def ln_gathered(k, rec, gb, perm, tag):
59	    v = k.nc.vector
60	    mv = k.tile("mv_" + tag, [T, 2], F32, "const")
61	    k.gates["ln_" + tag] = v.bn_aggr(mv[:], rec[:, :, 80:86])
62	    rstd = rstd_of(k, mv, tag)
63	    x = rec[:].bitcast(BF)[:, :, 0:COLS]
64	    h = k.tile("h_" + tag, [T, D], area="act_m" if tag == "m" else "act")
65	    v.tensor_scalar(h[:].rearrange("t (r c) -> t r c", r=8), x, mv[:, 0:1], rstd[:], ALU.subtract, ALU.mult)
66	    return transpose_h(k, h, gb, perm, tag)
~~~

The question here is how the changed cross_kv.py reads around need_values and values, and whether any unit after V51 could run a flush before the weighted product of the last tile.

~~~text
$ cat -n src/whisper/cross_kv.py | sed -n '7,75p'
7	class CrossKV:
8	    def __init__(self, k):
9	        self.k, self.fill, self.n, self.keys_done, self.tiles = k, k.fill, 0, False, 0
10	        self.memT = k.tile("memT", [128, KT, KEYS], area="later")
11	        self.KTp = k.tile("KTp", [128, 3, KEYS], area="later")
12	        k.nc.gpsimd.memset(self.KTp[0:64, 2, :], 0.0)
13	        unit = {"T": self.mem_tiles, "K": self.keys, "H": self.last_head_keys, "V": self.values}
14	        for what in PLAN["kv_order"].split():
15	            self.fill.add(unit[what[0]], int(what[1]), int(what[2:] or 0))
16	    def need_keys(self):
17	        while not self.keys_done:
18	            self.fill.emit(1)
19	        self.fill.flush()
20	    def need_values(self, t):
21	        while self.tiles <= t:
22	            self.fill.emit(1)
23	        if self.tiles == t + 1:
24	            self.fill.flush()
25	    def frames(self, half):
26	        return slice(384 * half, 384 * half + 384)
27	    def mem_tiles(self, t, half):
28	        k = self.k
29	        at = f"k{(2 * t + half) % 3}" if t < 3 else f"S{t % 2}{'ab'[half]}"
30	        ps = k.bank(at, [128, 5, 128], BF, "memT_ps")
31	        transposes(k, ps, [k.mem_raw[t][:, 5 * half + i::KT] for i in range(5)])
32	        self.fill.flush()
33	        [copy] = copies(k, "DA"[half])
34	        self.fill.later(copy, self.memT[:, 5 * half:5 * half + 5, 128 * t:128 * t + 128], ps[:])
35	    def keys(self, half, i):
36	        k, nc, frames = self.k, self.k.nc, self.frames(half)
37	        if i == 0:
38	            self.fill.flush()
39	            self.kp = [k.bank((("k0", "k1"), ("k2", "t0"))[half][p], name="k_ps") for p in range(2)]
40	        for p, ps in enumerate(self.kp):
41	            nc.tensor.matmul(ps[:, 0:384], k.w_ck[:, i, 128 * p:128 * p + 128], self.memT[:, i, frames], start=(i == 0), stop=(i == KT - 1))
42	        if i == KT - 1:
43	            if half == 0:
44	                vbias_columns(k, "t0")
45	            for p, ps in enumerate(self.kp):
46	                self.fill.later(nc.scalar.activation, self.KTp[:, p, frames], ps[:, 0:384], AF.Identity, bias=k.vb[:, p:p + 1])
47	    def last_head_keys(self, first, _):
48	        k, nc = self.k, self.k.nc
49	        if first == 0:
50	            self.k4 = k.bank("k0", name="k4_ps")
51	        for i in (first, first + 1):
52	            for half in range(2):
53	                nc.tensor.matmul(self.k4[64 * half:64 * half + 64, 0:384], k.w_ck[:, i, 256:320], self.memT[:, i, self.frames(half)], start=(i == 0), stop=(i == KT - 1))
54	        if first == KT - 2:
55	            self.keys_done = True
56	            for half in range(2):
57	                rows = slice(64 * half, 64 * half + 64)
58	                dst = self.KTp[64:128, 2, self.frames(half)]
59	                self.fill.later(nc.scalar.activation, dst, self.k4[rows, 0:384], AF.Identity, bias=k.vb[rows, 2:3])
60	    def values(self, t, part):
61	        k = self.k
62	        if part == 0:
63	            self.fill.flush()
64	            self.n += 1
65	            self.vp = k.bank(f"k{self.n % 2}", name="v_ps")
66	        ps, steps = self.vp, range(5 * part, 5 * part + 5)
67	        contract(k, ps[:, 0:320], lambda i: self.memT[:, i, 128 * t:128 * t + 128], lambda i: k.w_cv[:, i, :], steps, part == 0, part == 1)
68	        if part == 1:
69	            self.tiles += 1
70	            [copy] = copies(k, PLAN["v_evac"][t])
71	            self.fill.later(self.store_values, copy, t, ps)
72	    def store_values(self, copy, t, ps):
73	        evac = copy(self.k.Vaug[:, t, :, 0:64], ps[:, 0:320].rearrange("p (h d) -> p h d", h=GH))
74	        apart(self.k, evac, self.k.ones_fill[t], "values and ones are alternating columns, which Tile takes as one span")
~~~

layernorm.py lines 24-25 emit only under tag c, and stages.py calls that tag once, so 49 units end at V51, and no unit follows it. Thus lines 23-24 of cross_kv.py deliver tile 5's copy inside weighted(5), before its products. The question is whether removing just that flush turns the last product into a bad read.

The flush in need_values (cross_kv.py 23-24) guards Vaug[:, 5, :, 0:64]. V51 is the 49th unit and queues store_values for tile 5 in fill.late; no later values unit flushes it. Without the flush, weighted(5) in cross_attn.py 74 emits its five products while the value columns of tile 5 have no write through Vaug, only the memset of columns 64 to 128. The drain in line 89 copies the values too late. Earlier tiles are flushed by the next tile's part 0. The run should stop with a bad read on Vaug, reported as uninitialized or potentially conflicting.

~~~diff
--- a/src/whisper/cross_kv.py
+++ b/src/whisper/cross_kv.py
@@ -20,8 +20,6 @@
     def need_values(self, t):
         while self.tiles <= t:
             self.fill.emit(1)
-        if self.tiles == t + 1:
-            self.fill.flush()
     def frames(self, half):
         return slice(384 * half, 384 * half + 384)
     def mem_tiles(self, t, half):
~~~

Likely a bad read: the matmul in cross_attn.py line 74 should read Vaug tile 5, columns 0 to 64, before store_values writes them, and the check on reads should report uninitialized or potentially conflicting bytes.

~~~text
tile_stack_olmo_olmoed_whisper.py: 49 modules, 2219 lines
E   concourse.bass_interp.WorkerFailure: Worker process crashed during simulation: 1 (exit code 1), 4 (exit code 1), 5 (exit code 1), 6 (exit code 1), 7 (exit code 1)
E   Worker 1 raised RuntimeError: Attempt to read data for sbuf tensor Vaug_3316 (id: 321) accessed memory that's potentially conflicting with
E     - wd1_0_2587 (debug: Some(OpDebugInfo(OpDebugInfoData { op_name: None, tensorizer_id: None, filename: Some("tile_stack_olmo_olmoed_whisper.py"), lineno: Some(58), bass_funcname: Some("common_arena__Area.tile"), kernel_name: Some("test_tile_stack_olmo_olmoed_whisper:timed_kernel"), 
E    [len(self.mem_ids) = 381]
E   caused by RuntimeError: in instruction I-7095: OpDebugInfo(OpDebugInfoData { op_name: None, tensorizer_id: None, filename: Some("tile_stack_olmo_olmoed_whisper.py"), lineno: Some(1841), bass_funcname: Some("whisper_cross_attn__weigh_frames.<locals>.weighted"), kernel_name: Some("test_tile_stack_olmo_olmoed_whisper:timed_kernel"), 
E   (The other workers' errors are in this exception's `raised`, and on stderr.)
1 failed
~~~

## Why

In src/whisper/cross_kv.py, values queues store_values for each finished tile, and the next tile's part 0 flushes it. V51 is the last of the 49 units in kv_order, so tile 5 has no successor; the flush in need_values emits its copy into Vaug inside weighted(5), before the products. The change moves the queue into Fill and keeps that flush. With only the flush removed, the run stopped in weighted: a read of Vaug met bytes potentially conflicting with wd1_0. The message does not name the tile. The pass does not isolate the maskq copy from causal, the early slices or the renamed tiles.

In these runs, the kernel passed where the last tile's queued copy was emitted before its products, and failed where that copy was left to the later drain.

Read before the verdict: src/whisper/cross_attn.py:12-91, src/whisper/plan.py:1-60, src/common/constants.py:1-30, src/whisper/stages.py:1-70, src/whisper/cross_kv.py:1-80, src/common/arena.py:1-75, src/schedule.py:24-84.
